# Will this change to a Trainium2 kernel pass its check?

The kernel runs 3 model parts in a row (whispe, codegen350, persimmon) on the 8 cores of one Trainium2 chip. It is written with Tile and Bass and kept as a source tree under src/, which a build step joins into one file. The check builds it, runs it in the instruction-level simulator with the race detector on, and compares the outputs with a reference. The source before the change passes.

## The change

~~~diff
--- a/src/codegen350/loads.py
+++ b/src/codegen350/loads.py
@@ -1,5 +1,5 @@
 from src.common.stream import by_chunk, chunked, gated
-BEHIND = {8: "r_mix0"}
+BEHIND = {8: "r_h1"}
 def loads(K):
     m, w = K.mem, lambda n: K.ins["codegen350_" + n]
     wu, wd = by_chunk(w("w_up")), w("w_down").rearrange("(k p) n -> p k n", p=128)
--- a/src/codegen350/order.py
+++ b/src/codegen350/order.py
@@ -15,14 +15,17 @@
     heads(K, 0)
     K.pool.wait_ge(*quadnorm.arrived(K, 4))
     before.deal(K, 2)
+    for k in (2, 3):
+        fuse.chunk(K, k)
     heads(K, 1)
     before_out.send(K, 0)
     before_out.send(K, 1)
-    for k in (2, 3):
+    for k in (4, 5):
         fuse.upper(K, k)
     ffn.up(K, 1, 0)
     ffn.gelu(K, 1, 0)
-    fuse.upper(K, 4)
+    for k in (6, 7):
+        fuse.upper(K, k)
     K.pe.wait_ge(S.rr, 4)
     K.pe.wait_ge(S.ev, 6)
     K.pe.wait_ge(S.hs, 5)
@@ -33,7 +36,7 @@
     K.act.preload_act_table_set("exp_and_others")
     K.pe.wait_ge(S.ve, 2)
     scores.maxima_row(K, HEADS, 3, 1, on_dve=True)
-    for k in (2, 3, 4):
+    for k in (4, 5, 6, 7):
         fuse.lower(K, k)
     ffn.hidden(K, 1, 0, 0)
     qkv.wait_heads(K)
@@ -56,8 +59,6 @@
             ffn.down(K, 1, n, T)
         ffn.deal(K, 1, n)
     scores.score_half(K, HEADS, 4, 0, 1, banks=(5, 6))
-    for k in (5, 6):
-        fuse.chunk(K, k)
     scores.maxima_row(K, HEADS, 4, 0, on_dve=True)
     softmax.piece(K, HEADS, 4, 0, 0)
     softmax.piece(K, HEADS, 4, 0, 1)
@@ -68,7 +69,6 @@
     softmax.values(K, HEADS, 4, 0, 0)
     softmax.values(K, HEADS, 4, 0, 1)
     ffn.mixed(K, 0)
-    fuse.chunk(K, 7)
     ffn.hidden(K, 0, 0, 0)
     ffn.hidden(K, 0, 0, 1)
     out.add(K, 1)
--- a/src/persimmon/config.py
+++ b/src/persimmon/config.py
@@ -3,9 +3,10 @@
 NAME = "persimmon_"
 CHUNKS, TILES, PIECES = 8, 8, 4
 DOWN = (2, 3, 4, 5, 6, 7, 0, 1)
+WD = [(k, n) for n in range(2) for k in (2, 4, 6)] + [(2, 2), (4, 2), (0, 0), (0, 1), (6, 2), (0, 2), (2, 3), (4, 3), (6, 3), (0, 3)]
 BLOCK = 5
 TILE0 = 20
-LOADS = [*(f"wu{c + 8 * f}" for c in range(8) for f in range(2)), *(f"wd{k}{n}" for n in range(4) for k in DOWN[::2]), "bd"]
+LOADS = [*(f"wu{c + 8 * f}" for c in range(8) for f in range(2)), *(f"wd{k}{n}" for k, n in WD), "bd"]
 def load(name):
     return len(FIRST) + len(SECOND) + LOADS.index(name)
 
--- a/src/persimmon/loads.py
+++ b/src/persimmon/loads.py
@@ -1,7 +1,7 @@
 from src.common.kit import quarter, row
 from src.common.stream import gated
-from src.persimmon.config import DOWN
-BEHIND = {0: "r_h0", 5: "r_h4", 17: "r_h5"}
+from src.persimmon.config import WD
+BEHIND = {8: "r_h3", 12: "r_h4", 24: "r_h5"}
 def loads(K):
     S, m, w = K.sem, K.mem, lambda n: K.ins["persimmon_" + n]
     wu = w("w_up").rearrange("(f j p u) n -> p (f j) u n", f=2, j=4, u=2)
@@ -9,10 +9,7 @@
     gates = {0: [(S.fu, 8)], 2: [(S.q, 9), (S.tab, 1)], 4: [(S.q, 9)], 6: [(S.zp, 3)]}
     out = [
         *[(m.wu3[:, c], wu[:, c // 2, c % 2]) for low in range(8) for c in (low, low + 8)],
-        *[
-            (m.wd3[:, k : k + 2, quarter(n, 512)], wd[:, k : k + 2, quarter(n, 512)], *gates[k])
-            for n in range(4) for k in DOWN[::2]
-        ],
+        *[(m.wd3[:, k : k + 2, quarter(n, 512)], wd[:, k : k + 2, quarter(n, 512)], *gates[k]) for k, n in WD],
         (m.bd3[:], row(w("b_down")), (S.dn, 12)),
     ]
     return gated(K, out, BEHIND)
--- a/src/whispe/order.py
+++ b/src/whispe/order.py
@@ -91,33 +91,28 @@
     for step, *what in steps:
         step(*what)
 def blocks(K):
+    oproj.turn(K, 1)
     K.pe.wait_ge(K.sem.tq4, 2)
-    consts.warm(K, 10, 0)
-    oproj.turn(K, 1)
     consts.warm(K, 5, 0)
     oproj.project(K, 1)
-    consts.warm(K, 14, 0)
+    oproj.turn(K, 2)
+    consts.warm(K, 5, 0)
+    oproj.project(K, 2)
+    quadnorm.combine(K, 1)
+    oproj.finish(K, 1)
     for m in range(4):
         ffn.up(K, 0, m)
         if m == 0:
-            quadnorm.combine(K, 1)
-            oproj.finish(K, 1)
+            quadnorm.combine(K, 2)
+            oproj.finish(K, 2)
+            quadnorm.turn(K, 1, 1)
         if m == 2:
-            quadnorm.turn(K, 1, 1)
-            oproj.turn(K, 2)
-        if m == 3:
-            oproj.project(K, 2)
+            quadnorm.turn(K, 2, 2)
     ffn.down_first(K, 0)
-    quadnorm.combine(K, 2)
-    oproj.finish(K, 2)
     pieces(K, 0)
     deal(K, 0)
     for m in range(4):
         ffn.up(K, 1, m)
-        if m == 0:
-            quadnorm.turn(K, 2, 2)
-        if m % 2:
-            fuse.chunk(K, m // 2)
     tables.widen(K)
     ffn.down_first(K, 1)
     pieces(K, 1)
@@ -134,6 +129,8 @@
             tables.turn(K)
         if m == 2:
             quadnorm.turn(K, 3, 0)
+        if m % 2:
+            fuse.chunk(K, m // 2)
     ffn.down_first(K, 2)
     out.add(K, 1)
     next_norm.read(K, 1)
~~~

## Review

The diff reorders whispe's blocks: oproj.turn(K, 1) now stands before the wait on tq4, and oproj.turn(K, 2), oproj.project(K, 2), quadnorm.combine and oproj.finish move ahead of or into the first ffn.up loop. Starting from that hunk: what stands before and after blocks in src/whispe/order.py, and what does the tq4 wait precede?

~~~text
$ cat -n src/whispe/order.py | sed -n '60,139p'
60	        scores.score_unit(K, HEADS, r, r, T, h)
61	    def row(r, bank=None):
62	        scores.maxima_row(K, HEADS, r, r, bank=bank)
63	    def mix(b):
64	        if b == 0:
65	            exchange.wait_hello(K)
66	        oproj.deal_mix(K, b)
67	    def norm():
68	        quadnorm.combine(K, 0)
69	        oproj.finish(K, 0)
70	    steps = [
71	        (piece, 0), (piece, 1),
72	        (values, 0), (piece, 2), (unit, 1, 1, 0),
73	        (values, 1), (piece, 3), (unit, 1, 1, 1),
74	        (values, 2), (piece, 4), (unit, 2, 0, 0),
75	        (values, 3), (piece, 5), (K.pe.wait_ge, S.colv, 2), (row, 1, 7),
76	        (values, 4), (values, 5), (mix, 0),
77	        (piece, 6), (piece, 7), (unit, 2, 0, 1),
78	        (piece, 8), (unit, 2, 1, 0), (values, 6),
79	        (values, 7), (piece, 9), (unit, 2, 1, 1),
80	        (values, 8), (piece, 10),
81	        (values, 9), (piece, 11), (oproj.turn, K, 0),
82	        (values, 10), (row, 2), (vectors.quad_tables, K),
83	        (values, 11), (mix, 1), (oproj.project, K, 0),
84	        (piece, 12), (piece, 13),
85	        (piece, 14), (norm,), (values, 12),
86	        (values, 13), (piece, 15),
87	        (values, 14), (piece, 16),
88	        (values, 15), (piece, 17), (quadnorm.turn, K, 0, 0),
89	        (values, 16), (values, 17), (mix, 2),
90	    ]
91	    for step, *what in steps:
92	        step(*what)
93	def blocks(K):
94	    K.pe.wait_ge(K.sem.tq4, 2)
95	    consts.warm(K, 10, 0)
96	    oproj.turn(K, 1)
97	    consts.warm(K, 5, 0)
98	    oproj.project(K, 1)
99	    consts.warm(K, 14, 0)
100	    for m in range(4):
101	        ffn.up(K, 0, m)
102	        if m == 0:
103	            quadnorm.combine(K, 1)
104	            oproj.finish(K, 1)
105	        if m == 2:
106	            quadnorm.turn(K, 1, 1)
107	            oproj.turn(K, 2)
108	        if m == 3:
109	            oproj.project(K, 2)
110	    ffn.down_first(K, 0)
111	    quadnorm.combine(K, 2)
112	    oproj.finish(K, 2)
113	    pieces(K, 0)
114	    deal(K, 0)
115	    for m in range(4):
116	        ffn.up(K, 1, m)
117	        if m == 0:
118	            quadnorm.turn(K, 2, 2)
119	        if m % 2:
120	            fuse.chunk(K, m // 2)
121	    tables.widen(K)
122	    ffn.down_first(K, 1)
123	    pieces(K, 1)
124	    deal(K, 1)
125	    out.add(K, 0)
126	    next_norm.read(K, 0)
127	    for m in range(4):
128	        ffn.up(K, 2, m)
129	        if m == 0:
130	            quadnorm.combine(K, 3)
131	            next_norm.finish(K, 0)
132	            fuse.columns(K)
133	        if m == 1:
134	            tables.turn(K)
135	        if m == 2:
136	            quadnorm.turn(K, 3, 0)
137	    ffn.down_first(K, 2)
138	    out.add(K, 1)
139	    next_norm.read(K, 1)
~~~

The whispe hunk in the diff moves oproj.turn and oproj.finish for indices 1 and 2, and oproj.project for index 2. Which waits, PSUM banks and semaphore increments do these functions carry, and does oproj.turn(K, 1) itself wait for what tq4 stood for?

~~~text
$ cat -n src/whispe/oproj.py | sed -n '1,60p'
1	from src.common import quadnorm
2	from src.common.softmax import mix
3	from src.common.exchange import HERE, deal_tokens
4	from src.common.kit import ALU, BF, quarter, rows_of
5	from src.common.stream import landed
6	from src.whispe.config import HEADS, load
7	def deal_mix(K, b):
8	    S, m = K.sem, K.mem
9	    mix(K, HEADS, b, b)
10	    K.pool.wait_ge(S.mix, b + 1)
11	    deal_tokens(K, m.mixg[:, b], m.mix[:, b], S.r_mix[b])
12	def turn(K, b):
13	    S, m = K.sem, K.mem
14	    out = quadnorm.chain_bank(K, b).bitcast(BF)[:, 640:896]
15	    if b == 0:
16	        K.pe.wait_ge(S.mq, 2)
17	    elif b == 1:
18	        K.pe.wait_ge(S.mix, 3)
19	    else:
20	        K.pe.wait_ge(S.hs, 1)
21	    K.pe.wait_ge(S.r_mix[b], HERE)
22	    for s in range(8):
23	        ins = K.pe.transpose(out[:, 32 * s : 32 * s + 32], m.mixg[:, b, s, :], m.ident[0:32, 0:32])
24	    ins.then_inc(S.mt, 1)
25	    K.dve.wait_ge(S.mt, b + 1)
26	    K.dve.tensor_copy(out=m.mixgT[:, b % 2], in_=out.rearrange("p (s t) -> p s t", s=8)).then_inc(S.mg, 1)
27	def project(K, b):
28	    S, m, out = K.sem, K.mem, quadnorm.chain_bank(K, b)[:, 0:256]
29	    if b == 0:
30	        for j in range(4):
31	            K.dve.wait_ge(*landed(K, load(f"xq{j}")))
32	    K.pe.wait_ge(S.mg, b + 1)
33	    for j in range(4):
34	        K.pe.matmul(out[rows_of(j)], lhsT=m.ones[0:1, 0:32], rhs=m.bo1[0:1, quarter(j)], start=True, stop=False)
35	    for s in range(8):
36	        if b == 0 and s % 2 == 0:
37	            K.pe.wait_ge(*landed(K, load(f"wo{s // 2}")))
38	        for j in range(4):
39	            ins = K.pe.matmul(out[rows_of(j)], lhsT=m.mixgT[:, b % 2, s, :], rhs=m.wo1[:, s, quarter(j)], start=False, stop=s == 7)
40	    ins.then_inc(S.zp, 1)
41	    K.dve.wait_ge(S.zp, b + 1)
42	    K.dve.tensor_tensor(out=m.z[:, b, :], in0=out, in1=m.xq[:, b, :], op=ALU.add).then_inc(S.zc, 1)
43	    K.dve.wait_ge(S.zc, b + 1)
44	    quadnorm.read(K, b, m.z[:, b, :])
45	def finish(K, b):
46	    m = K.mem
47	    quadnorm.finish(K, b, m.z[:, b, :], m.tableq[:, 0, :], m.tableq[:, 1, :], tables=(K.sem.tq4, 2))
~~~

The lines showed oproj.turn(K, 1) does not wait for tq4; it has mix 3 and r_mix. They also showed that turn for index 2 makes the PE wait for hs 1 (oproj.py:20), and the change puts that ahead of ffn.up(K, 0, m). Hazards so far: a PE self-block on hs, chain_bank sharing, and counts of mt, mg, zp, zc. Who increments hs, and who waits on it?

~~~text
$ grep -rnE 'S\.hs\b|sem\.hs\b|def chain_bank|tq4|"hs"' src
src/common/vectors.py:36:        K.act.copy(out=m.tableq[:, a : a + 2, :], in_=m.bank(a, 2).rearrange("p (a c) -> p a c", a=2)[:, :, 0:256]).then_inc(S.tq4, 1)
src/common/fold.py:7:        K.pe.wait_ge(S.hs, f + 3 if f < 3 else f + 2)
src/common/quadnorm.py:4:def chain_bank(K, q):
src/common/quadnorm.py:47:    K.act.copy(out=m.hT[:, q, :], in_=out).then_inc(S.hs, 1)
src/common/quadnorm.py:48:    K.pool.wait_ge(S.hs, q + 1)
src/common/sems.py:10:    small col colv tab tp4 tq4
src/whispe/order.py:94:    K.pe.wait_ge(K.sem.tq4, 2)
src/whispe/oproj.py:20:        K.pe.wait_ge(S.hs, 1)
src/whispe/oproj.py:47:    quadnorm.finish(K, b, m.z[:, b, :], m.tableq[:, 0, :], m.tableq[:, 1, :], tables=(K.sem.tq4, 2))
src/persimmon/order.py:7:    K.pe.wait_ge(K.sem.hs, 6)
src/persimmon/out.py:11:        K.pe.wait_ge(S.hs, 6)
src/codegen350/tables.py:19:    K.pe.wait_ge(S.hs, 3)
src/codegen350/order.py:28:    K.pe.wait_ge(S.hs, 5)
~~~

The lines of oproj.py showed that turn and project both write the PSUM bank given by quadnorm.chain_bank and that project calls quadnorm.read and oproj.finish calls quadnorm.finish. Which bank does each index get, which semaphores do combine, turn and finish count, and is their order fixed by index?

~~~text
$ cat -n src/common/quadnorm.py | sed -n '1,80p'
1	from src.common.exchange import HERE, gather
2	from src.common.kit import ALU, BF, EPS
3	DV0 = 12
4	def chain_bank(K, q):
5	    return K.mem.bank(7 if q in (0, 2) else 6)
6	def read(K, q, src):
7	    S, st, mv = K.sem, K.mem.stat[:, q, :], K.mem.mv[:, q, :]
8	    K.dve.bn_stats(out=st, in_=src).then_inc(S.dv, 1)
9	    K.dve.wait_ge(S.dv, DV0 + 4 * q + 1)
10	    K.dve.bn_aggr(out=mv, in_=st).then_inc(S.dv, 1)
11	    K.dve.wait_ge(S.dv, DV0 + 4 * q + 2)
12	    K.dve.scalar_tensor_tensor(out=mv[:, 1:2], in0=mv[:, 0:1], scalar=mv[:, 0:1], in1=mv[:, 1:2], op0=ALU.mult, op1=ALU.add).then_inc(S.cmb, 1)
13	def combine(K, q):
14	    S, m = K.sem, K.mem
15	    K.pe.wait_ge(S.cmb, q + 1)
16	    K.pe.matmul(chain_bank(K, q)[:, 256:258], lhsT=m.quad[:].rearrange("k j t -> k (j t)"), rhs=m.mv[:, q, :], start=True, stop=True).then_inc(S.cmo, 1)
17	def finish(K, q, src, gain=None, bias=None, tables=None):
18	    S, m = K.sem, K.mem
19	    mom = chain_bank(K, q)[:, 256:258]
20	    cent, out, var, rstd = m.cent[:, q % 2, :], m.hq[:, q % 2, :], m.var[:, q : q + 1], m.rstd[:, q : q + 1]
21	    K.dve.wait_ge(S.cmo, q + 1)
22	    K.dve.tensor_scalar(out=var, in0=mom[:, 0:1], scalar1=mom[:, 0:1], scalar2=mom[:, 1:2], op0=ALU.mult, op1=ALU.subtract).then_inc(S.dv, 1)
23	    K.dve.wait_ge(S.dv, DV0 + 4 * q + 3)
24	    K.dve.tensor_scalar(out=var, in0=var, scalar1=-1.0, scalar2=EPS, op0=ALU.mult, op1=ALU.add).then_inc(S.vr, 1)
25	    K.pool.wait_ge(S.vr, q + 1)
26	    K.pool.tensor_tensor(out=rstd, in0=var, in1=m.half[:], op=ALU.pow).then_inc(S.pw, 1)
27	    if gain is not None:
28	        if tables:
29	            K.dve.wait_ge(*tables)
30	        K.dve.scalar_tensor_tensor(out=cent, in0=src, scalar=mom[:, 0:1], in1=gain, op0=ALU.subtract, op1=ALU.mult).then_inc(S.dv, 1)
31	        K.dve.wait_ge(S.dv, DV0 + 4 * q + 4)
32	    K.dve.wait_ge(S.pw, q + 1)
33	    if q >= 2:
34	        K.dve.wait_ge(S.tq, q - 1)
35	    if gain is not None:
36	        K.dve.scalar_tensor_tensor(out=out, in0=cent, scalar=rstd, in1=bias, op0=ALU.mult, op1=ALU.add).then_inc(S.hq, 1)
37	    else:
38	        K.dve.tensor_scalar(out=out, in0=src, scalar1=mom[:, 0:1], scalar2=rstd, op0=ALU.subtract, op1=ALU.mult).then_inc(S.hq, 1)
39	def turn(K, q, slot):
40	    S, m = K.sem, K.mem
41	    out = chain_bank(K, q).bitcast(BF)[:, 640:896]
42	    K.pe.wait_ge(S.hq, q + 1)
43	    for u in range(2):
44	        t = K.pe.transpose(out[:, 128 * u : 128 * u + 128], m.hq[:, q % 2, u:256:2], m.ident[:])
45	    t.then_inc(S.tq, 1)
46	    K.act.wait_ge(S.tq, q + 1)
47	    K.act.copy(out=m.hT[:, q, :], in_=out).then_inc(S.hs, 1)
48	    K.pool.wait_ge(S.hs, q + 1)
49	    gather(K, m.every[:, slot], m.hT[:, q, :], S.r_h[q])
50	def gathered(K, slot, c):
51	    j, u = divmod(c, 2)
52	    at = 32 * (4 * u + j)
53	    return K.mem.every[:, slot, :, at : at + 32]
54	def arrived(K, q):
55	    return K.sem.r_h[q], HERE
~~~

hs is incremented at quadnorm.py:47, so turn for index 2 needs only one quadnorm.turn. The heavier hazard is dv: quadnorm.read for 2 waits on the DVE for 12+4*2+1=21 (quadnorm.py:9), while quadnorm.finish for 1, which adds two, now stands behind it. Who else increments, clears or waits on dv, cmb or zc, and who else calls project, read or finish?

~~~text
$ grep -rnE 'S\.dv\b|sem\.dv\b|DV0|S\.cmb\b|S\.zc\b|clear|quadnorm\.(read|finish)|oproj\.' src
src/common/quadnorm.py:3:DV0 = 12
src/common/quadnorm.py:8:    K.dve.bn_stats(out=st, in_=src).then_inc(S.dv, 1)
src/common/quadnorm.py:9:    K.dve.wait_ge(S.dv, DV0 + 4 * q + 1)
src/common/quadnorm.py:10:    K.dve.bn_aggr(out=mv, in_=st).then_inc(S.dv, 1)
src/common/quadnorm.py:11:    K.dve.wait_ge(S.dv, DV0 + 4 * q + 2)
src/common/quadnorm.py:12:    K.dve.scalar_tensor_tensor(out=mv[:, 1:2], in0=mv[:, 0:1], scalar=mv[:, 0:1], in1=mv[:, 1:2], op0=ALU.mult, op1=ALU.add).then_inc(S.cmb, 1)
src/common/quadnorm.py:15:    K.pe.wait_ge(S.cmb, q + 1)
src/common/quadnorm.py:22:    K.dve.tensor_scalar(out=var, in0=mom[:, 0:1], scalar1=mom[:, 0:1], scalar2=mom[:, 1:2], op0=ALU.mult, op1=ALU.subtract).then_inc(S.dv, 1)
src/common/quadnorm.py:23:    K.dve.wait_ge(S.dv, DV0 + 4 * q + 3)
src/common/quadnorm.py:30:        K.dve.scalar_tensor_tensor(out=cent, in0=src, scalar=mom[:, 0:1], in1=gain, op0=ALU.subtract, op1=ALU.mult).then_inc(S.dv, 1)
src/common/quadnorm.py:31:        K.dve.wait_ge(S.dv, DV0 + 4 * q + 4)
src/whispe/norm_in.py:10:    ins.then_inc(S.dv, 1)
src/whispe/norm_in.py:11:    K.dve.wait_ge(S.dv, 2 * i + 1)
src/whispe/norm_in.py:12:    K.dve.bn_aggr(out=mv, in_=st.rearrange("p g s -> p (g s)")).then_inc(S.dv, 1)
src/whispe/norm_in.py:13:    K.dve.wait_ge(S.dv, 2 * i + 2)
src/whispe/order.py:66:        oproj.deal_mix(K, b)
src/whispe/order.py:69:        oproj.finish(K, 0)
src/whispe/order.py:81:        (values, 9), (piece, 11), (oproj.turn, K, 0),
src/whispe/order.py:83:        (values, 11), (mix, 1), (oproj.project, K, 0),
src/whispe/order.py:96:    oproj.turn(K, 1)
src/whispe/order.py:98:    oproj.project(K, 1)
src/whispe/order.py:104:            oproj.finish(K, 1)
src/whispe/order.py:107:            oproj.turn(K, 2)
src/whispe/order.py:109:            oproj.project(K, 2)
src/whispe/order.py:112:    oproj.finish(K, 2)
src/whispe/oproj.py:42:    K.dve.tensor_tensor(out=m.z[:, b, :], in0=out, in1=m.xq[:, b, :], op=ALU.add).then_inc(S.zc, 1)
src/whispe/oproj.py:43:    K.dve.wait_ge(S.zc, b + 1)
src/whispe/oproj.py:44:    quadnorm.read(K, b, m.z[:, b, :])
src/whispe/oproj.py:47:    quadnorm.finish(K, b, m.z[:, b, :], m.tableq[:, 0, :], m.tableq[:, 1, :], tables=(K.sem.tq4, 2))
src/persimmon/norm.py:5:    quadnorm.read(K, 5, K.mem.y[:, ROWS, :])
src/persimmon/norm.py:8:    quadnorm.finish(K, 5, K.mem.y[:, ROWS, :])
src/codegen350/norm.py:4:    quadnorm.read(K, 3 + b, K.mem.y[:, b, :])
src/codegen350/norm.py:7:    quadnorm.finish(K, 3 + b, m.y[:, b, :], m.tableq[:, 2, :], m.tableq[:, 3, :])
~~~

From the diff, persimmon's weight loads take a new order WD and a new BEHIND, so the landed counts and the queue gates both shift. Which function in src/common/stream.py turns the list and BEHIND into queue waits and landing counts, and what does a gate block on that queue?

~~~text
$ cat -n src/common/stream.py | sed -n '1,60p'
1	from src.common.exchange import HERE
2	from src.common.sems import RING
3	def stream(K, first, loads, depth=RING):
4	    ring = K.sem.ring
5	    for k, (dst, src, *gates) in enumerate(loads, first):
6	        for gate in gates:
7	            K.sp.wait_ge(*gate)
8	        if k >= RING:
9	            K.sp.wait_ge(ring[k % RING], 16 * (k // RING))
10	        if k >= depth and depth < RING:
11	            K.sp.wait_ge(ring[(k - depth) % RING], 16 * ((k - depth) // RING + 1))
12	        K.sp.dma_start(out=dst, in_=src).then_inc(ring[k % RING], 16)
13	def gated(K, loads, behind):
14	    for at, name in behind.items():
15	        loads[at] = (*loads[at], (getattr(K.sem, name), HERE))
16	    return loads
17	def landed(K, k):
18	    return K.sem.ring[k % RING], 16 * (k // RING + 1)
19	def by_chunk(ap):
20	    return ap.rearrange("(j p u) n -> p j u n", j=4, u=2)
21	def chunked(t):
22	    return t.rearrange("p (j u) n -> p j u n", u=2)
~~~

The grep showed dv incremented in quadnorm.py and at norm_in.py:10 and :12, nowhere cleared; in stream.py a gate is a wait on the SP queue ahead of the load. The dv sum needs the base of 12 confirmed. How many i does src/whispe/norm_in.py run over, on which engine does line 10 increment, and can it add more than 12?

~~~text
$ cat -n src/whispe/norm_in.py | sed -n '1,40p'
1	from src.common.kit import ACT, ALU, BF, EPS, block
2	from src.common.stream import landed
3	from src.whispe.config import load
4	def stats(K, i):
5	    S, m = K.sem, K.mem
6	    st, mv, rstd = m.stat1[:, i], m.mv1[:, i, :], m.rstd1[:, i : i + 1]
7	    K.dve.wait_ge(*landed(K, load(f"x{i}")))
8	    for g in range(2):
9	        ins = K.dve.bn_stats(out=st[:, g, :], in_=m.x[:, i, 512 * g : 512 * g + 512])
10	    ins.then_inc(S.dv, 1)
11	    K.dve.wait_ge(S.dv, 2 * i + 1)
12	    K.dve.bn_aggr(out=mv, in_=st.rearrange("p g s -> p (g s)")).then_inc(S.dv, 1)
13	    K.dve.wait_ge(S.dv, 2 * i + 2)
14	    K.dve.tensor_scalar(out=rstd, in0=mv[:, 1:2], scalar1=EPS, scalar2=None, op0=ALU.add).then_inc(S.st, 1)
15	    K.pool.wait_ge(S.st, i + 1)
16	    K.pool.tensor_tensor(out=rstd, in0=rstd, in1=m.half[:], op=ALU.pow).then_inc(S.pw1, 1)
17	def normalize(K, i):
18	    S, m = K.sem, K.mem
19	    K.dve.wait_ge(S.pw1, i + 1)
20	    x = m.x[:, i, :]
21	    K.dve.tensor_scalar(out=x, in0=x, scalar1=m.mv1[:, i, 0:1], scalar2=m.rstd1[:, i : i + 1], op0=ALU.subtract, op1=ALU.mult).then_inc(S.nrm, 1)
22	def turned(K, b):
23	    return K.mem.bank(2 * (b % 2), 2).bitcast(BF).rearrange("p (c t) -> p c t", c=8)
24	def turn(K, i):
25	    S, m, b = K.sem, K.mem, i // 2
26	    K.pe.wait_ge(S.nrm, i + 1)
27	    if b == 2 and i % 2 == 0:
28	        K.pe.wait_ge(S.hev, 8)
29	    for c in range(8):
30	        j, u = divmod(c, 2)
31	        at = 128 * (i % 2)
32	        ins = K.pe.transpose(turned(K, b)[:, c, at : at + 128], m.x[:, i, 256 * j + u : 256 * (j + 1) : 2], m.ident[:])
33	    ins.then_inc(S.tr, 1)
34	def gain(K, b):
35	    S, m = K.sem, K.mem
36	    engines = (K.act,) if b < 2 else (K.act, K.dve)
37	    K.act.wait_ge(S.colv, 1)
38	    for eng in engines:
39	        eng.wait_ge(S.tr, 2 * b + 2)
40	    for c in range(8):
~~~

Whether the DVE really takes project for 2 before finish for 1 depends on how the engine handles are made and whether anything reorders their instructions. From src/main.py, the entry of the build: what are K.dve and K.pe, is there one stream per engine, and in which order do the whispe calls run before blocks?

~~~text
$ cat -n src/main.py | sed -n '1,80p'
1	from contextlib import ExitStack
2	from src.common.arena import Arena
3	from src.common.kit import BF, Kit
4	from src.common.sems import Sems
5	from src.schedule import layers
6	ALL = ("core_a", "core_b", "hbm")
7	def input_shard_spec():
8	    spec = {}
9	    for layer in ("whispe", "codegen350"):
10	        spec |= {f"{layer}_w_{n}": (None, ALL) for n in ("q", "k", "v", "up")}
11	        spec |= {f"{layer}_b_up": (ALL,), f"{layer}_w_down": (ALL, None)}
12	    spec |= {f"whispe_b_{n}": (ALL,) for n in ("q", "k", "v")}
13	    spec["codegen350_w_o"] = (ALL, None)
14	    spec |= {"persimmon_w_up": (None, ALL), "persimmon_b_up": (ALL,), "persimmon_w_down": (ALL, None)}
15	    return spec
16	def tile_stack_whispe_codegen350_persimmon_kernel(tc, ins, outs):
17	    nc = tc.nc
18	    with ExitStack() as stack:
19	        K = Kit(tc, ins, outs, Arena(nc, stack), Sems(tc))
20	        K.y0 = nc.dram_tensor("y0_rows", [512, 1024], BF, addr_space="Shared")
21	        K.y0b = nc.dram_tensor("y0_last", [256, 1024], BF, addr_space="Shared")
22	        K.y1 = nc.dram_tensor("y1_rows", [512, 1024], BF, addr_space="Shared")
23	        K.y2 = [nc.dram_tensor(f"y2_cols{n}", [256, 512], BF, addr_space="Shared") for n in range(4)]
24	        layers(K)
~~~

blocks was shown at order.py:93, with index 0 handled in the steps list above it. Do the first lines of src/whispe/order.py run every norm_in call before blocks, and is quadnorm.finish for 0 reached before then, so that dv stands at a known count on entry?

~~~text
$ cat -n src/whispe/order.py | sed -n '1,60p'
1	from src.codegen350 import norm as next_norm
2	from src.codegen350 import tables
3	from src.common import consts, exchange, quadnorm, scores, softmax, vectors
4	from src.persimmon import fuse
5	from src.whispe import ffn, first_scores, norm_in, oproj, out, qkv
6	from src.whispe.config import HEADS
7	def heads(K):
8	    K.act.preload_act_table_set("exp_and_others")
9	    keep_columns = vectors.first_columns(K)
10	    consts.warm(K, 44, 6)
11	    stats(K, 0)
12	    for i in (0, 1):
13	        norm_in.normalize(K, i)
14	        norm_in.turn(K, i)
15	    keep_columns()
16	    consts.warm(K, 12, 6)
17	    stats(K, 1)
18	    norm_in.gain(K, 0)
19	    for i in (2, 3):
20	        norm_in.normalize(K, i)
21	        norm_in.turn(K, i)
22	    stats(K, 2)
23	    qkv.project(K, 0)
24	    norm_in.gain(K, 1)
25	    keep(K, 0)
26	    for i in (4, 5):
27	        norm_in.normalize(K, i)
28	        norm_in.turn(K, i)
29	    qkv.project(K, 1)
30	    norm_in.gain(K, 2)
31	    keep(K, 1)
32	    qkv.project_qk(K, 2)
33	    first_scores.part(K, 0)
34	    qkv.project_v(K, 2)
35	    keep(K, 2)
36	    exchange.hello(K)
37	    K.pe.wait_ge(K.sem.hevv, 4)
38	    first_scores.part(K, 1)
39	    K.pe.wait_ge(K.sem.qe, 9)
40	    K.pe.wait_ge(K.sem.aug, 12)
41	    scores.score_unit(K, HEADS, 1, 1, 0, 0, (K.sem.hev, 20))
42	    scores.score_unit(K, HEADS, 1, 1, 0, 1, (K.sem.mp, 3))
43	    consts.warm(K, 4, 6)
44	    scores.maxima_row(K, HEADS, 0, 0)
45	    vectors.later_vectors(K)
46	    consts.warm(K, 7, 6)
47	def stats(K, b):
48	    for i in (2 * b, 2 * b + 1):
49	        norm_in.stats(K, i)
50	def keep(K, b):
51	    for x in range(3):
52	        qkv.keep(K, b, x)
53	def rounds(K):
54	    S = K.sem
55	    def piece(n):
56	        softmax.piece(K, HEADS, n // 6, n // 6, n % 6)
57	    def values(n):
58	        softmax.values(K, HEADS, n // 6, n // 6, n % 6)
59	    def unit(r, T, h):
60	        scores.score_unit(K, HEADS, r, r, T, h)
~~~

norm_in adds two per i on the DVE, and stats 0 to 2 cover i 0 to 5, so its share of dv is 2*6=12; main.py did not show the handles, only Kit and layers. From the import in main.py: in src/common/kit.py, is K.dve a plain single engine handle, or does it buffer or reorder instructions?

~~~text
$ cat -n src/common/kit.py | sed -n '1,70p'
1	from concourse import mybir
2	BF, F32 = mybir.dt.bfloat16, mybir.dt.float32
3	ACT, ALU, AX = mybir.ActivationFunctionType, mybir.AluOpType, mybir.AxisListType
4	CORES = [list(range(8))]
5	EPS = 1e-5
6	class Kit:
7	    def __init__(self, tc, ins, outs, mem, sem):
8	        self.tc, self.nc, self.ins, self.outs, self.mem, self.sem = tc, tc.nc, ins, outs, mem, sem
9	        nc = tc.nc
10	        self.pe, self.act, self.dve, self.pool, self.sp = nc.tensor, nc.scalar, nc.vector, nc.gpsimd, nc.sync
11	def row(vec, first=0, count=None):
12	    v = vec[first : first + count] if count else vec[:]
13	    return v.rearrange("(o c) -> o c", o=1)
14	def heads(h):
15	    return slice(64 * h, 64 * h + 64)
16	def block(b):
17	    return slice(256 * b, 256 * b + 256)
18	def quarter(j, width=256):
19	    return slice(width * j, width * (j + 1))
20	def rows_of(j):
21	    return slice(32 * j, 32 * j + 32)
22	def halves_first(ap):
23	    return ap.rearrange("q (T s p) -> q s T p", T=2, s=8)
~~~

main.py hands over to layers in src/schedule.py. Does that file call heads, rounds and blocks of whispe one after another, so that finish for 0 precedes and the codegen350 readers 3 and 4 follow, leaving nothing that could lift dv while the DVE waits?

~~~text
$ cat -n src/schedule.py | sed -n '1,60p'
1	from src.codegen350 import config as second
2	from src.codegen350 import loads as second_loads
3	from src.codegen350 import order as codegen350
4	from src.common import consts, quadnorm, stream, vectors
5	from src.common.exchange import SENT
6	from src.common.outputs import landed_rows, store
7	from src.persimmon import config as third
8	from src.persimmon import loads as third_loads
9	from src.persimmon import order as persimmon
10	from src.persimmon.out import landed_on
11	from src.whispe import config as first
12	from src.whispe import loads as first_loads
13	from src.whispe import order as whispe
14	def prelude(K):
15	    consts.first_vectors(K)
16	    consts.units(K)
17	    consts.masks(K)
18	def weights(K):
19	    stream.stream(K, 0, first_loads.first_loads(K))
20	    whispe_weights = first_loads.loads(K)
21	    stream.stream(K, first.load("wo0"), whispe_weights[:2])
22	    vectors.small_loads(K)
23	    stream.stream(K, first.load("wo2"), whispe_weights[2:])
24	    stream.stream(K, first.load("xq0"), first_loads.own_tokens(K))
25	    stream.stream(K, second.load("wq"), second_loads.loads(K))
26	    stream.stream(K, third.load("wu0"), third_loads.loads(K))
27	    K.sp.wait_ge(*quadnorm.arrived(K, 5))
28	    landed_rows(K, K.sp, (0, 1), K.sem.got0)
29	def finish(K):
30	    S = K.sem
31	    K.pool.wait_ge(S.sent, 15 * SENT)
32	    K.pool.wait_ge(S.sent_y, 9 * 8)
33	    K.pool.wait_ge(S.sent_p0, 6 * SENT)
34	    K.pool.wait_ge(S.sent_p1, 4 * SENT)
35	    landed_on(K, K.dve, 1)
36	    landed_on(K, K.dve, 2)
37	    landed_on(K, K.act, 3)
38	    K.pool.nop().then_inc(S.fin, 1)
39	    K.act.nop().then_inc(S.fin, 1)
40	def layers(K):
41	    S, m = K.sem, K.mem
42	    prelude(K)
43	    done = {(S.got0, 1): [K.y0[:, :]], (S.got0b, 1): [K.y0b[:, :]], (S.got1, 1): [K.y1[:, :]], **{(S.got2[n], 1): [K.y2[n][:, :]] for n in range(4)}, (S.fin, 2): [*(t[:] for t in m.placed), m.psum[:]]}
44	    with K.tc.tile_critical(name="layers", done=done):
45	        weights(K)
46	        whispe.heads(K)
47	        whispe.rounds(K)
48	        whispe.blocks(K)
49	        codegen350.layer(K)
50	        persimmon.layer(K)
51	        finish(K)
52	    store(K)
~~~

The open question left on the decisive hazard is whether Tile keeps the program order of one engine. In lib/concourse/tile.py or its neighbours, how do wait_ge and the scheduler treat the order of instructions on one engine, and is a wait on an unreachable count reported as a deadlock?

~~~text
$ grep -rnE '[Dd]eadlock|program order|in-order|reorder' lib/concourse
(library or docs, not printed)
~~~

schedule.py:44-48 showed heads, rounds and blocks emitted in turn in one tile_critical, and kit.py:10 one nc.vector handle; whether one engine's order is kept stays open. On those lines dv stands at 18+1=19 where the DVE waits for 21. What does the check report?

## Verdict

1. The change alters whispe/order.py so that project(1), turn(2), project(2) precede combine(1) and finish(1); it also moves fuse calls and reorders persimmon loads.
2. dv count: norm_in.py:10-12 adds 2 for each of i 0 to 5, 12 in all. On the DVE quadnorm.read adds 2 per index (quadnorm.py:8, 10), and finish adds 2 where a gain is given, as oproj.finish does (quadnorm.py:22, 30). The grep showed no other increments and no clear. read(0) and finish(0) give 16, read(1) gives 18.
3. Before: finish(1) raised dv to 20 before project(2) called read(2), whose wait for 12+4*2+1=21 (line 9) was met by bn_stats.
4. Now: oproj.py:44 runs read(2) first. bn_stats raises dv to 19, and the same DVE waits for 21. The two missing increments belong to finish(1), which is behind that wait on nc.vector (kit.py:10). It never ends. Then read(2) never reaches cmb 3, and combine(2) on the PE blocks too.
5. turn(2) waits for hs 1 (oproj.py:20), which quadnorm.turn(0) gives (line 47; order.py:88): closed. Banks: index 1 has bank 6, index 2 bank 7 (line 5), so these two do not collide.
6. Open: the persimmon and codegen350 load gates, the fuse moves, tq4 against turn(1) in bank 6, and whether the build keeps engine order (likely). Step 4 weighs most: deadlock.

Forecast: deadlock.

## The check

~~~text
tile_stack_whispe_codegen350_persimmon.py: 40 modules, 1504 lines
E   concourse.bass_interp.DeadlockException: Deadlock detected!
Core 2 deadlocked waiting for Sem189 (r_h1), sem=0 is_ge 16 in I-282
Core 2 deadlocked waiting for Sem139 (tq), sem=1 is_ge 2 in I-1360
Core 2 deadlocked waiting for Sem136 (vr), sem=1 is_ge 2 in I-1324
Core 2 deadlocked waiting for Sem133 (dv), sem=19 is_ge 21 in I-1314
Core 2 deadlocked waiting for Sem134 (cmb), sem=2 is_ge 3 in I-1343
(cores stuck: [0, 1, 2, 3, 4, 5, 6, 7]; every core's waits and its program are in check.log)
1 failed
~~~

## Finding the cause

The output answered that the check stops with a deadlock: dv is 19 where 21 is wanted, in I-1314. From the name I-1314 in that output: which lines of check.log show what the DVE runs just after that instruction, and which source line blocks?

~~~text
$ grep -rnE 'I-(1310|1311|1312|1313|1314|1315|1316|1317|1323|1324|1343|1360|282)\b' check.log
17: Core 2 deadlocked waiting for Sem189 (r_h1), sem=0 is_ge 16 in instruction I-282
18: Core 2 deadlocked waiting for Sem139 (tq), sem=1 is_ge 2 in instruction I-1360
19: Core 2 deadlocked waiting for Sem136 (vr), sem=1 is_ge 2 in instruction I-1324
20: Core 2 deadlocked waiting for Sem133 (dv), sem=19 is_ge 21 in instruction I-1314
21: Core 2 deadlocked waiting for Sem134 (cmb), sem=2 is_ge 3 in instruction I-1343
89: I-1316: DVE TensorScalarPtr wait:S[dv]>=22 out=[dt.float32@timed_kernel/mv_163_set+5:[[12, 128], [1, 1]]] in=[dt.float32@timed_kernel/mv_163_set+4:[[12, 128], [1, 1]], dt.float32@timed_kernel/mv_163_set+4:[[12, 128], [1, 1]], dt.float32@timed_kernel/mv_163_set+5:[[12, 128], [1, 1]]] op0=AluOpType.mult reverse0=Fals
4842: Core 1 deadlocked waiting for Sem189 (r_h1), sem=0 is_ge 16 in instruction I-282
4843: Core 1 deadlocked waiting for Sem139 (tq), sem=1 is_ge 2 in instruction I-1360
4844: Core 1 deadlocked waiting for Sem136 (vr), sem=1 is_ge 2 in instruction I-1324
4845: Core 1 deadlocked waiting for Sem133 (dv), sem=19 is_ge 21 in instruction I-1314
4846: Core 1 deadlocked waiting for Sem134 (cmb), sem=2 is_ge 3 in instruction I-1343
4914: I-1316: DVE TensorScalarPtr wait:S[dv]>=22 out=[dt.float32@timed_kernel/mv_163_set+5:[[12, 128], [1, 1]]] in=[dt.float32@timed_kernel/mv_163_set+4:[[12, 128], [1, 1]], dt.float32@timed_kernel/mv_163_set+4:[[12, 128], [1, 1]], dt.float32@timed_kernel/mv_163_set+5:[[12, 128], [1, 1]]] op0=AluOpType.mult reverse0=Fa
7824: Core 7 deadlocked waiting for Sem189 (r_h1), sem=0 is_ge 16 in instruction I-282
7825: Core 7 deadlocked waiting for Sem139 (tq), sem=1 is_ge 2 in instruction I-1360
7826: Core 7 deadlocked waiting for Sem136 (vr), sem=1 is_ge 2 in instruction I-1324
7827: Core 7 deadlocked waiting for Sem133 (dv), sem=19 is_ge 21 in instruction I-1314
7828: Core 7 deadlocked waiting for Sem134 (cmb), sem=2 is_ge 3 in instruction I-1343
7896: I-1316: DVE TensorScalarPtr wait:S[dv]>=22 out=[dt.float32@timed_kernel/mv_163_set+5:[[12, 128], [1, 1]]] in=[dt.float32@timed_kernel/mv_163_set+4:[[12, 128], [1, 1]], dt.float32@timed_kernel/mv_163_set+4:[[12, 128], [1, 1]], dt.float32@timed_kernel/mv_163_set+5:[[12, 128], [1, 1]]] op0=AluOpType.mult reverse0=Fa
12753: Core 3 deadlocked waiting for Sem189 (r_h1), sem=0 is_ge 16 in instruction I-282
12754: Core 3 deadlocked waiting for Sem139 (tq), sem=1 is_ge 2 in instruction I-1360
12755: Core 3 deadlocked waiting for Sem136 (vr), sem=1 is_ge 2 in instruction I-1324
12756: Core 3 deadlocked waiting for Sem133 (dv), sem=19 is_ge 21 in instruction I-1314
12757: Core 3 deadlocked waiting for Sem134 (cmb), sem=2 is_ge 3 in instruction I-1343
(88 lines in all)
~~~

The check.log search on I-1314 is to place the blocked wait. Beyond it, the diff moved fuse.chunk calls and the persimmon gates. From the diff's fuse calls: which lines of src/persimmon/fuse.py write banks and count fu, and on what do they wait?

~~~text
$ grep -rnE . src/persimmon/fuse.py
1:from src.common.kit import ACT, ALU
2:from src.common.stream import landed
3:from src.persimmon.config import load
4:GAIN, BIAS, UP = 8, 16, 4
5:def upper(K, c):
6:    S, m = K.sem, K.mem
7:    j, u = divmod(c, 2)
8:    K.act.wait_ge(*landed(K, load(f"wu{8 + c}")))
9:    if c >= 4:
10:        K.act.wait_ge(S.fu, c - 3)
11:    K.act.activation(out=m.tmp3[:, c % 4, :], in_=m.wu3[:, 8 + c, :], func=ACT.Copy, scale=m.colb[:, u, GAIN + 4 + j : GAIN + 5 + j]).then_inc(S.fa, 1)
12:def lower(K, c):
13:    S, m = K.sem, K.mem
14:    j, u = divmod(c, 2)
15:    K.dve.wait_ge(*landed(K, load(f"wu{c}")))
16:    if c == 0:
17:        K.dve.wait_ge(S.zp, 3)
18:    K.dve.wait_ge(S.fa, c + 1)
19:    g0 = m.colb[:, u, GAIN + j : GAIN + j + 1]
20:    K.dve.scalar_tensor_tensor(out=m.w3[:, c, :], in0=m.wu3[:, c, :], scalar=g0, in1=m.tmp3[:, c % 4, :], op0=ALU.mult, op1=ALU.add).then_inc(S.fu, 1)
21:def chunk(K, c):
22:    upper(K, c)
23:    lower(K, c)
24:def columns(K):
25:    m = K.mem
26:    src = m.colb[:, 0:2, BIAS : BIAS + 8].rearrange("p u r -> p r u").unsqueeze(3).broadcast_to([128, 8, 2, 32])
27:    K.dve.tensor_copy(out=m.bcol[:].rearrange("p (r u) x -> p r u x", u=2), in_=src).then_inc(K.sem.bc, 1)
28:def bias_rows(K):
29:    S, m = K.sem, K.mem
30:    K.pe.wait_ge(S.bc, 1)
31:    K.pe.wait_ge(S.ea, 8)
32:    K.pe.wait_ge(S.ev, 8)
33:    for n in range(2):
34:        for s in range(4):
35:            for g in range(4):
36:                c = 4 * s + g
37:                if n == 0:
38:                    K.pe.wait_ge(*landed(K, load(f"wu{c}")))
39:                ins = K.pe.matmul(
40:                    m.bank(n)[32 * g : 32 * g + 32], lhsT=m.bcol[:, c, :], rhs=m.wu3[:, c, 512 * n : 512 * n + 512], start=s == 0, stop=s == 3
(56 lines in all)
~~~

check.log line 20 showed I-1314 waiting for dv 21, and line 89 I-1316 on the DVE waiting for dv 22 on slot 2 of mv, so line 9 of quadnorm.py blocks; the fuse lines write w3 and tmp3, read wu3, and count fu in call order. From these tile names and tmp3: where does src/common/arena.py place them, and which other tiles lie there?

~~~text
$ grep -rnE 'w3|tmp3|mixg|m\.z\b|"z"|xq|colb|cent|hq|def |place|over' src/common/arena.py
5:def lay(at, *rows):
17:A2, _ = lay(BASE, ("tmp3", [128, 4, 1024], BF), ("wide", [128, 2, 4, 128], BF))
22:    ("w3", [128, 8, 1024], BF),
37:    ("veca", [9, 256], BF), ("vecb", [24, 256], BF), ("cola", [128, 4, 9], F32), ("colb", [128, 4, 24], F32),
44:    ("mix", [128, 5, 2, 128], BF), ("mixT", [128, 2, 256], BF), ("mixg", [32, 3, 8, 128], BF), ("mixgT", [128, 2, 8, 32], BF), ("xq", [128, 3, 256], BF), ("z", [128, 3, 256], F32),
46:    ("cent", [128, 2, 256], F32), ("hq", [128, 2, 256], BF), ("hT", [128, 6, 256], BF),
50:E1, _ = lay(E["mixg"][2], ("bcol", [128, 16, 32], BF), ("bup3", [128, 8], F32))
55:    def __init__(self, nc, stack):
58:        self.placed = []
64:                    self.placed.append(t)
65:    def bank(self, i, n=1):
~~~

The fuse search showed that lower for chunk 0 makes the DVE wait for zp 3, which project for index 2 supplies. The diff hunk moves turn and project across ffn.up(K, 0, m). Which PSUM banks and DVE or ACT waits does src/whispe/ffn.py use, so that a patch placing finish for 1 before project for 2 blocks nothing?

~~~text
$ cat -n src/whispe/ffn.py | sed -n '1,70p'
1	from src.common import ffn, quadnorm
2	from src.common.stream import landed
3	from src.whispe.config import CHUNKS, load
4	PIECES = ((0, 0), (0, 1), (1, 0), (1, 1))
5	def up(K, b, m):
6	    if m == 0:
7	        K.pe.wait_ge(*quadnorm.arrived(K, b))
8	        if b == 0:
9	            K.pe.wait_ge(*landed(K, load("wu0")))
10	            K.pe.wait_ge(*landed(K, load("wu1")))
11	            K.act.wait_ge(K.sem.colv, 2)
12	    ffn.up(K, 4 * b + m, m, K.mem.wu1, CHUNKS, lambda c: quadnorm.gathered(K, b, c))
13	    if m % 2:
14	        if (b, m) == (2, 1):
15	            K.act.wait_ge(K.sem.dn, 4)
16	        for t in (m - 1, m):
17	            ffn.gelu(K, 4 * b + t, K.mem.colb[:, 2 + t % 2, t // 2 : t // 2 + 1], K.mem.hid[:, b % 2, t, :])
18	def terms(K, b):
19	    return [(K.mem.hid[:, b % 2, k, :], K.mem.wd1[:, k, :]) for k in range(4)]
20	def down_first(K, b):
21	    S = K.sem
22	    K.pe.wait_ge(S.ge, 4 * b + 2)
23	    if b == 0:
24	        K.pe.wait_ge(*landed(K, load("wd0")))
25	    for n, T in PIECES:
26	        ffn.down(K, b, n, T, terms(K, b)[:2], stop=False)
27	def down(K, b, n, T):
28	    S, mem = K.sem, K.mem
29	    if (n, T) == (0, 0):
30	        K.pe.wait_ge(S.ge, 4 * b + 4)
31	        if b == 0:
32	            K.pe.wait_ge(*landed(K, load("wd1")))
33	    ffn.down(K, b, n, T, terms(K, b)[2:], start=False)
34	    sent = [(S.sent_p0, 32)] if b == 2 and n == 0 else []
35	    ffn.keep(K, b, n, T, mem.part[:, b % 2, T, 512 * n : 512 * n + 512], sent)
36	def deal(K, b, n):
37	    S, mem, half = K.sem, K.mem, slice(512 * n, 512 * n + 512)
38	    ffn.deal(K, b, n, mem.pe[:, b, :, half], mem.part[:, b % 2, :, half], S.r_p[b][n], (S.sent_p0, S.sent_p1)[b % 2])
~~~

The arena search showed tmp3's list starting at BASE and the list E1 at mixg's address, but not where the lists with w3, colb, z, cent and hq start; ffn.py showed whispe up waits for arrived. From that file: which tiles do tmp3, wu3, w3 and wd3 share bytes with?

~~~text
$ cat -n src/common/arena.py | sed -n '1,70p'
1	from math import prod
2	from concourse import mybir
3	from src.common.kit import BF, F32
4	BASE, TOP = 16512, 229344
5	def lay(at, *rows):
6	    plan = {}
7	    for name, shape, dtype in rows:
8	        plan[name] = (shape, dtype, at)
9	        at += (prod(shape[1:]) * (4 if dtype == F32 else 2) + 31) // 32 * 32
10	    return plan, at
11	A, END_A = lay(
12	    BASE,
13	    ("x", [128, 6, 1024], BF), ("h1", [128, 8, 768], BF),
14	    ("wq1", [128, 8, 128], BF), ("wk1", [128, 8, 128], BF), ("wv1", [128, 8, 128], BF),
15	    ("bv1", [1, 128], BF), ("bo1", [1, 1024], BF),
16	)
17	A2, _ = lay(BASE, ("tmp3", [128, 4, 1024], BF), ("wide", [128, 2, 4, 128], BF))
18	A3, END_A3 = lay(BASE, ("wd3", [128, 8, 2048], BF))
19	B, END_B = lay(END_A, ("wo1", [128, 8, 1024], BF), ("wu1", [128, 8, 512], BF), ("wd1", [128, 4, 1024], BF))
20	B2, END_B2 = lay(
21	    END_A,
22	    ("w3", [128, 8, 1024], BF),
23	    ("turn_q", [128, 2, 256], BF), ("turn_1", [128, 2, 256], F32), ("turn_2", [128, 2, 256], F32), ("turn_v", [128, 256], BF),
24	    ("relu3", [128, 4, 256], F32), ("bd3", [1, 2048], BF), ("brow", [128, 1024], BF),
25	)
26	C, END_C = lay(
27	    END_B,
28	    ("wq2", [128, 8, 128], BF), ("wk2", [128, 8, 128], BF), ("wv2", [128, 8, 128], BF),
29	    ("wo2", [128, 1024], BF), ("wu2", [128, 8, 512], BF), ("wd2", [128, 4, 1024], BF),
30	)
31	D, END_D = lay(END_C, ("wu3", [128, 16, 1024], BF))
32	E, END_E = lay(
33	    END_D,
34	    ("ident", [128, 128], BF), ("ones", [128, 128], BF), ("sel", [128, 2, 32], BF),
35	    ("quad", [128, 4, 32], F32), ("mask_qk", [128, 128], BF), ("mask_kq", [128, 128], BF),
36	    ("swap", [128, 128], BF), ("s16", [128, 16], F32), ("s32", [128, 32], F32), ("half", [128, 1], F32),
37	    ("veca", [9, 256], BF), ("vecb", [24, 256], BF), ("cola", [128, 4, 9], F32), ("colb", [128, 4, 24], F32),
38	    ("bd12", [33, 1024], BF),
39	    ("vecq", [128, 256], BF), ("spread", [128, 128], BF), ("tableq", [128, 4, 256], BF),
40	    ("cos", [128, 512], BF), ("sin", [128, 512], BF), ("rcos", [128, 4, 16], BF), ("rsin", [128, 4, 16], BF),
41	    ("stat1", [128, 6, 2, 6], F32), ("mv1", [128, 6, 2], F32), ("rstd1", [128, 6], F32),
42	    ("qn", [128, 768], BF), ("kn", [128, 768], BF), ("qa", [128, 2, 768], BF), ("ka", [128, 2, 768], BF), ("v", [128, 6, 2, 65], BF),
43	    ("mcol", [128, 2, 4], BF), ("mpart", [128, 2, 2], BF), ("pT", [128, 4, 2, 256], BF), ("rsum", [128, 4], F32),
44	    ("mix", [128, 5, 2, 128], BF), ("mixT", [128, 2, 256], BF), ("mixg", [32, 3, 8, 128], BF), ("mixgT", [128, 2, 8, 32], BF), ("xq", [128, 3, 256], BF), ("z", [128, 3, 256], F32),
45	    ("stat", [128, 6, 6], F32), ("mv", [128, 6, 2], F32), ("var", [128, 6], F32), ("rstd", [128, 6], F32),
46	    ("cent", [128, 2, 256], F32), ("hq", [128, 2, 256], BF), ("hT", [128, 6, 256], BF),
47	    ("every", [128, 3, 8, 256], BF), ("hid", [128, 2, 4, 256], BF), ("part", [128, 2, 2, 1024], BF), ("pe", [128, 3, 2, 1024], BF),
48	    ("y", [128, 5, 256], BF), ("y3", [128, 4, 128], BF),
49	)
50	E1, _ = lay(E["mixg"][2], ("bcol", [128, 16, 32], BF), ("bup3", [128, 8], F32))
51	PRELUDE = ("s16", "s32")
52	assert A3["wd3"][2] + 6 * 4096 <= A["wq1"][2]
53	assert END_A3 <= END_A and END_B2 <= END_B and END_E <= TOP, (END_A3 - END_A, END_B2 - END_B, END_E - TOP)
54	class Arena:
55	    def __init__(self, nc, stack):
56	        stack.enter_context(nc.sbuf_tensor("arena", [128, TOP - BASE], mybir.dt.uint8))
57	        self.psum = stack.enter_context(nc.psum_tensor("banks", [128, 8 * 512], F32))
58	        self.placed = []
59	        for plan in (A, A2, A3, B, B2, C, D, E, E1):
60	            for name, (shape, dtype, at) in plan.items():
61	                t = nc.alloc_sbuf_tensor_at(name, shape, dtype, offset=at)
62	                setattr(self, name, t)
63	                if name not in PRELUDE:
64	                    self.placed.append(t)
65	    def bank(self, i, n=1):
66	        return self.psum[:, 512 * i : 512 * (i + n)]
~~~

The arena read above is to give the shared bytes. whispe ffn.up calls src/common/ffn.up, whose bank choice decides whether project and turn for 2, in the bank 7 that quadnorm.py:5 names, may stand inside the loop. From ffn.py:12: which bank does common ffn use, and which waits do up and gelu carry?

~~~text
$ grep -rnE 'def |bank|wait_ge|then_inc' src/common/ffn.py
3:def slot_of(K, t):
4:    return K.mem.bank(t % 4 // 2)[:, 256 * (t % 2) : 256 * (t % 2) + 256]
5:def bank_of(K, d):
6:    return K.mem.bank(d - 14 if d in (14, 15) else 2 + d % 4)
7:def up(K, t, m, weight, chunks, rhs):
10:        K.pe.wait_ge(S.ge, t - 2)
13:    ins.then_inc(S.up, 1)
14:def gelu(K, t, bias, hid):
15:    K.act.wait_ge(K.sem.up, t + 2 - t % 2)
16:    K.act.activation(out=halves_first(hid), in_=slot_of(K, t), func=ACT.Gelu_apprx_tanh, bias=bias).then_inc(K.sem.ge, 1)
17:def down(K, i, n, T, terms, start=True, stop=True):
21:        K.pe.wait_ge((S.ea, S.ev)[T], e - 1)
24:            bank_of(K, d), lhsT=l[:, 128 * T : 128 * T + 128], rhs=r[:, 512 * n : 512 * n + 512],
28:        ins.then_inc(S.dn, 1)
29:def keep(K, i, n, T, dst, sent=()):
33:        eng.wait_ge(*gate)
34:    eng.wait_ge(S.dn, d + 1)
35:    (K.act.copy if T == 0 else K.dve.tensor_copy)(out=dst, in_=bank_of(K, d)).then_inc((S.ea, S.ev)[T], 1)
36:def deal(K, i, n, dst, src, arrival, sent):
38:    K.pool.wait_ge(S.ea, e + 1)
39:    K.pool.wait_ge(S.ev, e + 1)
~~~

The arena lines showed w3 over wo1, tmp3 over x and wd3 over x and h1; ffn slots lie in banks 0 and 1, so project for 2 in bank 7 meets none of them. Still open is turn for 1 in bank 6 ahead of the tq4 wait. Which lines in src take banks 6 or 7?

~~~text
$ grep -rnE '\.bank\(|bank=|banks=|consts\.warm|def warm' src
src/common/consts.py:38:def warm(K, n, bank):
src/common/consts.py:40:        K.pe.matmul(K.mem.bank(bank)[:, 0:128], lhsT=K.mem.ident[:], rhs=K.mem.ident[:], start=True, stop=True)
src/common/vectors.py:17:    out = K.mem.bank(7).bitcast(BF)
src/common/vectors.py:33:        K.pe.matmul(m.bank(a)[:, 0:256], lhsT=m.spread[rows_of(a)][0:4], rhs=m.vecq[rows_of(a)][0:4], start=True, stop=True).then_inc(S.tp4, 1)
src/common/vectors.py:36:        K.act.copy(out=m.tableq[:, a : a + 2, :], in_=m.bank(a, 2).rearrange("p (a c) -> p a c", a=2)[:, :, 0:256]).then_inc(S.tq4, 1)
src/common/fold.py:4:    S, m, out = K.sem, K.mem, K.mem.bank(6)[:, 0:256]
src/common/fold.py:19:    K.dve.tensor_tensor(out=m.y[:, f, :], in0=m.bank(6)[:, 0:256], in1=residual, op=ALU.add).then_inc(S.yq, 1)
src/common/quadnorm.py:5:    return K.mem.bank(7 if q in (0, 2) else 6)
src/common/ffn.py:4:    return K.mem.bank(t % 4 // 2)[:, 256 * (t % 2) : 256 * (t % 2) + 256]
src/common/ffn.py:6:    return K.mem.bank(d - 14 if d in (14, 15) else 2 + d % 4)
src/common/scores.py:2:def score_half(K, A, r, b, T, banks=None, after=None):
src/common/scores.py:6:    out = [m.bank(banks[h], 2 if A.keys > 512 else 1) for h in range(2)]
src/common/scores.py:26:    q0, out = 256 * b + 128 * T, m.bank(A.score_banks[h], 2)
src/common/scores.py:34:def maxima_row(K, A, r, b, bank=None, on_dve=False):
src/common/scores.py:36:    out = m.bank(4 + n % 2 if bank is None else bank).bitcast(BF)[64:65, 0:512]
src/common/softmax.py:5:    bank = m.bank(4 + n % 2)
src/common/softmax.py:24:    bank = m.bank(A.mix_bank)
src/common/softmax.py:41:    rows = m.bank(A.mix_bank)[:, 0:260].rearrange("q (g c) -> q g c", g=4)
src/whispe/config.py:4:HEADS = Attention(keys=768, causal=False, piece0={0: 0, 1: 6, 2: 12}, score_banks=(0, 2), mix_bank=6)
src/whispe/norm_in.py:23:    return K.mem.bank(2 * (b % 2), 2).bitcast(BF).rearrange("p (c t) -> p c t", c=8)
src/whispe/order.py:10:    consts.warm(K, 44, 6)
src/whispe/order.py:16:    consts.warm(K, 12, 6)
src/whispe/order.py:43:    consts.warm(K, 4, 6)
src/whispe/order.py:46:    consts.warm(K, 7, 6)
src/whispe/order.py:61:    def row(r, bank=None):
src/whispe/order.py:62:        scores.maxima_row(K, HEADS, r, r, bank=bank)
src/whispe/order.py:96:    consts.warm(K, 5, 0)
src/whispe/order.py:99:    consts.warm(K, 5, 0)
src/whispe/first_scores.py:14:                m.bank(BANKS[T][h])[:, 0 : k1 - k0], lhsT=m.qn[heads(h), 128 * T : 128 * T + 128], rhs=m.kn[heads(h), k0:k1], start=True, stop=True
src/whispe/qkv.py:6:    return K.mem.bank(4 + b % 2)
src/whispe/qkv.py:8:    return K.mem.bank(6 + b % 2)[:, 0:256]
src/persimmon/fuse.py:40:                    m.bank(n)[32 * g : 32 * g + 32], lhsT=m.bcol[:, c, :], rhs=m.wu3[:, c, 512 * n : 512 * n + 512], start=s == 0, stop=s == 3
src/persimmon/fuse.py:45:        K.act.copy(out=m.brow[:, 512 * n : 512 * n + 512], in_=m.bank(n)).then_inc(S.be, 1)
src/persimmon/fuse.py:47:    S, m, out = K.sem, K.mem, K.mem.bank(7)[:, 0:8]
src/persimmon/order.py:8:    consts.warm(K, 20, 6)
src/persimmon/out.py:8:    S, m, out = K.sem, K.mem, K.mem.bank(6 + n % 2)[:, 0:128]
src/codegen350/config.py:6:HEADS = Attention(keys=512, causal=True, piece0={3: 18, 4: 22}, score_banks=(2, 3), mix_bank=7)
src/codegen350/tables.py:17:    out = m.bank(7).bitcast(BF)
src/codegen350/order.py:32:    scores.score_half(K, HEADS, 3, 1, 0, banks=(5, 6))
src/codegen350/order.py:56:    scores.score_half(K, HEADS, 4, 0, 0, banks=(5, 6))
(46 lines in all)
~~~

The bank search is to list the sites. tq4 is incremented at vectors.py:36 after a read of banks a and a+1, as the first search of tq4 showed. Which a values and which matmul waits does quad_tables have there, so that the wait may stand after turn for 1?

~~~text
$ cat -n src/common/vectors.py | sed -n '20,60p'
20	        ins = K.pe.transpose(out[:, 32 * v : 32 * v + n], part, K.mem.ident[0:n, 0:n])
21	    ins.then_inc(K.sem.col, 1)
22	    return out[:, 0:128].rearrange("p (v r) -> p v r", v=4)[:, :, 0:n]
23	def first_columns(K):
24	    src = columns(K, K.mem.veca, 9)
25	    def keep():
26	        K.dve.wait_ge(K.sem.col, 1)
27	        K.dve.tensor_copy(out=K.mem.cola[:], in_=src).then_inc(K.sem.colv, 1)
28	    return keep
29	def quad_tables(K):
30	    S, m = K.sem, K.mem
31	    K.pe.wait_ge(S.mx, 12)
32	    for a in range(4):
33	        K.pe.matmul(m.bank(a)[:, 0:256], lhsT=m.spread[rows_of(a)][0:4], rhs=m.vecq[rows_of(a)][0:4], start=True, stop=True).then_inc(S.tp4, 1)
34	    for a in (0, 2):
35	        K.act.wait_ge(S.tp4, a + 2)
36	        K.act.copy(out=m.tableq[:, a : a + 2, :], in_=m.bank(a, 2).rearrange("p (a c) -> p a c", a=2)[:, :, 0:256]).then_inc(S.tq4, 1)
37	def later_vectors(K):
38	    K.pe.wait_ge(K.sem.small, LANDED)
39	    src = columns(K, K.mem.vecb, 24)
40	    K.dve.wait_ge(K.sem.col, 2)
41	    K.dve.tensor_copy(out=K.mem.colb[:], in_=src).then_inc(K.sem.colv, 1)
~~~

vectors.py is to give the banks behind tq4. mix 3 is what turn for 1 waits on in oproj.py:18, so what it orders decides bank 6. Where is mix incremented in src/common/softmax.py, and which banks do values and piece read before that?

~~~text
$ grep -rnE 'def |bank|wait_ge|then_inc' src/common/softmax.py
3:def piece(K, A, r, b, k):
5:    bank = m.bank(4 + n % 2)
7:        K.pe.wait_ge(S.mq, r + 1)
9:        K.pe.wait_ge(S.ex, n - 1)
13:        ins = K.pe.matmul(bank[:, at : 256 * h + 256], lhsT=m.ka[:, h, 128 * k : 128 * k + 128], rhs=m.qa[:, h, 256 * b + f : 256 * b + 256], start=True, stop=not diagonal)
15:            ins = K.pe.matmul(bank[:, at : at + 128], lhsT=m.ident[:], rhs=m.mask_kq[:], start=False, stop=True)
16:    ins.then_inc(S.s2, 1)
17:    K.act.wait_ge(S.s2, n + 1)
19:        K.act.wait_ge(S.av, n - 3)
20:    both = bank.rearrange("k (h q) -> k h q", h=2)
21:    K.act.activation(out=m.pT[:, n % 4, :, f:256], in_=both[:, :, f:256], func=ACT.Exp, scale=SCALE).then_inc(S.ex, 1)
22:def values(K, A, r, b, k):
24:    bank = m.bank(A.mix_bank)
25:    K.pe.wait_ge(S.ex, n + 1)
27:        K.pe.wait_ge(S.mix, r)
29:            K.pe.wait_ge(S.mg, 4)
35:                bank[:, 65 * (2 * T + h) : 65 * (2 * T + h) + 65], lhsT=m.pT[:, n % 4, h, 128 * T : 128 * T + 128], rhs=m.v[:, k, h, :],
38:    ins.then_inc(S.av, 1)
39:def mix(K, A, r, b):
41:    rows = m.bank(A.mix_bank)[:, 0:260].rearrange("q (g c) -> q g c", g=4)
42:    K.dve.wait_ge(S.av, A.piece0[r] + A.chunks(b))
43:    K.dve.reciprocal(out=m.rsum[:].unsqueeze(2), in_=rows[:, :, 64:65]).then_inc(S.rs, 1)
44:    K.dve.wait_ge(S.rs, r + 1)
46:    K.dve.tensor_tensor(out=out, in0=rows[:, :, 0:64], in1=m.rsum[:].unsqueeze(2).broadcast_to([128, 4, 64]), op=ALU.mult).then_inc(S.mix, 1)
~~~

softmax.py:46 with whispe/config.py:4 showed that mix 3 follows the DVE's read of bank 6, and vectors.py:36 that tq4 covers banks 0 to 3, so turn for 1 may precede it. The diff's BEHIND entry r_h1 feeds SP's stuck I-282. In src/codegen350/loads.py, which further gates stand on the SP queue?

~~~text
$ cat -n src/codegen350/loads.py | sed -n '1,40p'
1	from src.common.stream import by_chunk, chunked, gated
2	BEHIND = {8: "r_h1"}
3	def loads(K):
4	    m, w = K.mem, lambda n: K.ins["codegen350_" + n]
5	    wu, wd = by_chunk(w("w_up")), w("w_down").rearrange("(k p) n -> p k n", p=128)
6	    out = [
7	        *[(chunked(t[:]), by_chunk(w(n))) for t, n in ((m.wq2, "w_q"), (m.wk2, "w_k"), (m.wv2, "w_v"))],
8	        (m.wo2[:], w("w_o")[:, :]),
9	        *[(chunked(m.wu2[:])[:, j], wu[:, j]) for j in range(4)],
10	        *[(m.wd2[:, k], wd[:, k]) for k in range(4)],
11	    ]
12	    return gated(K, out, BEHIND)
~~~

codegen350/loads.py showed r_h1 as the one gate in that list, and r_h1 comes from quadnorm.turn for 1, which needs finish for 1; SP's wait is thus a consequence. The patch moves combine and finish for 1 ahead of turn and project for 2. Does dv then reach 20 before read for 2, and does the check pass?

The message shows dv=19 where 21 is awaited in I-1314, the bn_aggr of quadnorm.read(2) on the DVE (quadnorm.py:9-10). norm_in gives 12, read(0) and finish(0) give 4, read(1) gives 2, and bn_stats of read(2) gives 1: 19. The other two belong to quadnorm.finish(1) (lines 22 and 30), and they stand behind I-1314 on the same engine, because the change put oproj.project(K, 2) before oproj.finish(K, 1) in whispe/order.py. The rest follows: vr stays at 1 for Pool, cmb stays at 2 for combine(2) on the PE, tq stays at 1 for ACT because turn(1) comes later on the PE, and r_h1 never arrives for SP.

~~~diff
--- a/src/whispe/order.py
+++ b/src/whispe/order.py
@@ -95,11 +95,11 @@
     K.pe.wait_ge(K.sem.tq4, 2)
     consts.warm(K, 5, 0)
     oproj.project(K, 1)
+    quadnorm.combine(K, 1)
+    oproj.finish(K, 1)
     oproj.turn(K, 2)
     consts.warm(K, 5, 0)
     oproj.project(K, 2)
-    quadnorm.combine(K, 1)
-    oproj.finish(K, 1)
     for m in range(4):
         ffn.up(K, 0, m)
         if m == 0:
~~~

The deadlock on dv should be gone: finish(1) lifts dv to 20, and bn_stats of read(2) to 21. The check will likely pass, with both projections still ahead of the ffn loop. The moved fuse calls and load gates have not yet run beyond this point, so a later fault there is possible.

~~~text
tile_stack_whispe_codegen350_persimmon.py: 40 modules, 1504 lines
Relative error of output 0 in the simulator: 3.332e-03
Relative error of output 1 in the simulator: 4.742e-03
Relative error of output 2 in the simulator: 5.692e-03
1 passed
~~~

The fix was run again with one part left out at a time (lines of the changed kernel):
- src/whispe/order.py:98: needed; without it: E   concourse.bass_interp.DeadlockException: Deadlock detected!
- src/whispe/order.py:101: needed; without it: E   concourse.bass_interp.WorkerRaceCondition: Worker process crashed during simulation: 1 (exit code 1), 2 (exit code 1), 3 (exit code 1), 4 (exit code 1), 5 (exit code 1), 6 (exit code 1), 7 (exit c

## Why

In src/whispe/order.py the change put oproj.project(K, 2) ahead of oproj.finish(K, 1). The project call ends in quadnorm.read(2), where the DVE waits for dv to reach 12+4*2+1=21 (quadnorm.py:9). norm_in gives 12, index 0 gives 4, read(1) gives 2 and the bn_stats of read(2) gives 1, so dv stopped at 19. The two missing increments belonged to finish(1), emitted behind that wait on the DVE. The failing run printed dv=19 against 21 in I-1314. The patch moved only combine(1) and finish(1), to directly after project(1), and the check passed; no run separates these two calls. In the source before the change and in the version that passed, finish(1) precedes project(2), whose dv threshold counts finish(1)'s two increments; the reverse order deadlocked.

Read before the verdict: src/whispe/order.py:60-139, src/whispe/oproj.py:1-60, src/common/quadnorm.py:1-80, src/common/stream.py:1-60, src/whispe/norm_in.py:1-40, src/main.py:1-80, src/whispe/order.py:1-60, src/common/kit.py:1-70, src/schedule.py:1-60.
